# Will this change to a Trainium2 kernel pass its check?

The kernel runs 3 model parts in a row (bertl, mixerl, mpt1b) on the 8 cores of one Trainium2 chip. It is written with Tile and Bass and kept as a source tree under src/, which a build step joins into one file. The check builds it, runs it in the instruction-level simulator with the race detector on, and compares the outputs with a reference. The source before the change passes.

## The change

~~~diff
--- a/src/bertl/attention.py
+++ b/src/bertl/attention.py
@@ -58,12 +58,14 @@
         transpose_mix(k, self.mix, mixT, 1, 3)
         self.own = arena.sb("mixA", [P, CORES, PAIRS, RUN], BF16)
         releases = [mixerl_tokens.receive_channels(k), *ffn.receive(k)]
-        k.exchange.all_to_all((self.own, self.own[:]), (mixT, mixT[:]), "R p k S c -> S p R k c", releases)
+        self.arrival = k.exchange.all_to_all((self.own, self.own[:]), (mixT, mixT[:]), "R p k S c -> S p R k c", releases)
     def spread(self):
         nc, arena = self.k.nc, self.k.arena
         kept, rest = arena.sb("mixK", [P, KT, KEPT], BF16), arena.sb("mixR", [P, KT, REST], BF16)
         at = self.own[:].rearrange("p (b g) k c -> p b (g k) c", b=2)
+        self.arrival.wait(nc.vector, nc.scalar)
         nc.vector.tensor_copy(out=kept[:, :, :RUN], in_=at[:, 0])
         nc.vector.tensor_copy(out=kept[:, :, RUN:], in_=at[:, 1, :, : KEPT - RUN])
-        return kept, rest, nc.scalar.copy(out=rest[:], in_=at[:, 1, :, KEPT - RUN :])
+        nc.scalar.copy(out=rest[:], in_=at[:, 1, :, KEPT - RUN :])
+        return kept, rest
 
--- a/src/bertl/layer.py
+++ b/src/bertl/layer.py
@@ -4,23 +4,28 @@
 from src.bertl.ffn import Ffn
 from src.bertl.out import rows
 from src.common.arena import Banks
-def start(k, tables):
+from src.mixerl import tokens as mixerl_tokens
+from src.mpt1b import norm as mpt1b_norm
+def start(k):
     attention = Attention(k)
     attention.transposes()
     k.consts.make_columns(Banks(k.arena, [0, 1]))
     k.consts.scale_columns("bq", PAIRS, SCALE)
     attention.projections()
+    mpt1b_norm.prepare(k)
+    mixerl_tokens.prepare(k)
     attention.run()
-    k.stream.add_late()
+    k.stream.hold()
     parts = proj.begin(k)
-    k.warm.run(12, 0)
+    k.rows.spread(Banks(k.arena, (0, 1, 2, 3)))
+    k.warm.run(4, 0)
     hT, rest = proj.run(k, attention, parts)
     ffn = Ffn(k)
     ffn.share("kept", hT)
     ffn.up("kept", 0)
     ffn.share("rest", rest.to_features())
-    tables()
     ffn.up("kept", 1)
+    k.stream.issue(2)
     ffn.take_down()
     ffn.down_other("kept")
     total = ffn.down_own("kept", (0, 1))
--- a/src/bertl/out.py
+++ b/src/bertl/out.py
@@ -13,7 +13,7 @@
     halves = [slice(h * CHUNK, (h + 1) * CHUNK) for h in range(2)]
     stats.normalize(y[:count, halves[0]], total.half(0))
     stats.normalize_act(y[:count, halves[1]], total.half(1))
-    gain, bias = k.consts.rows["gm0"], k.consts.rows["bm0"]
+    gain, bias = k.rows["gm0"], k.rows["bm0"]
     for cols in halves:
         gain_bias_rows(k, y[:count, cols], y[:count, cols], gain[:count, cols], bias[:count, cols])
     return y, RowsOut(k, f"y0_{name}", count, D, k.outs[0], pieces)
--- a/src/bertl/plan.py
+++ b/src/bertl/plan.py
@@ -3,7 +3,7 @@
 from src.common.dims import D, KT
 from src.common.loads import deep_chunks, interleaved, wide_chunks
 from src.common.tokens import BLOCK, KEPT, REST
-SETS = (("kept", KEPT, "b.out"), ("rest", REST, "b.rest"))
+SETS = (("kept", KEPT, "b.down"), ("rest", REST, "b.rest"))
 BUFS = [
     *(Buf(f"xs{t}", D * 2, "b.load", "b.load") for t in range(TT)),
     Buf("xT", KT * BLOCK * 2, "b.load", "b.attn"),
@@ -25,10 +25,10 @@
     *(Buf(f"hid_{n}{i}", UNIT_TILES * t * 2, "b.proj", last) for n, t, last in SETS for i in range(2)),
     *(Buf(f"back_{n}", KT * t * 2, "b.proj", last) for n, t, last in SETS),
     *(Buf(f"{f}_{n}", KT * t * 2, "b.down", last) for n, t, last in SETS for f in ("forth", "zT")),
-    *(Buf(n, D * 2, "b.up", "b.rest") for n in ("gm0", "bm0")),
-    Buf("gb_rows", 4 * D * 2, "b.up", "b.up"),
+    *(Buf(n, D * 2, "b.proj", "b.rest") for n in ("gm0", "bm0")),
+    Buf("packed_rows", 4 * D * 2, "b.load", "b.proj"),
     Buf("y_kept", D * 2, "b.out", "m.up"),
-    Buf("y_rest", D * 2, "b.rest", "m.up"),
+    Buf("y_rest", D * 2, "m.join", "m.up"),
 ]
 def loads(k):
     ins = k.ins
--- a/src/bertl/proj.py
+++ b/src/bertl/proj.py
@@ -3,7 +3,7 @@
 from src.common.loads import ROWS
 from src.common.norm import RowStats
 from src.common.tokens import KEPT, REST
-from src.common.transpose import gain_bias_features, to_features
+from src.common.transpose import to_features
 HALVES = [slice(h * CHUNK, (h + 1) * CHUNK) for h in range(2)]
 class Part:
     def __init__(self, k, name, banks, places):
@@ -14,7 +14,7 @@
     def begin(self):
         k, rows, x = self.k, self.rows, self.k.take(f"x_{self.name}")
         for ps, cols in zip(self.ps, HALVES):
-            k.nc.tensor.matmul(ps[:rows], lhsT=k.consts.ones[0:1, :rows], rhs=k.consts.rows["bo"][0:1, cols], start=True, stop=False)
+            k.nc.tensor.matmul(ps[:rows], lhsT=k.consts.ones[0:1, :rows], rhs=k.consts.singles["bo"][0:1, cols], start=True, stop=False)
             k.nc.tensor.matmul(ps[:rows], lhsT=k.consts.ident[:rows, :rows], rhs=x[:rows, cols], start=False, stop=False)
     def project(self, mix, w):
         for ps, cols in zip(self.ps, HALVES):
@@ -38,8 +38,7 @@
 def run(k, attention, parts):
     w = [k.stream.take("wo0.0"), k.stream.take("wo0.1")]
     kept, rest = parts
-    mix_kept, mix_rest, copied = attention.spread()
-    k.stream.resume(copied)
+    mix_kept, mix_rest = attention.spread()
     kept.project(mix_kept, w)
     kept.normalize()
     rest.project(mix_rest, w)
--- /dev/null
+++ b/src/common/arrival.py
@@ -0,0 +1,7 @@
+class Arrival:
+    def __init__(self, sem, count, tile):
+        self.sem, self.count, self.tile = sem, count, tile
+    def wait(self, *engines):
+        for engine in engines:
+            engine.wait_ge(self.sem, engine.to_reg(self.count), synchronizes=[engine.lower_ap(self.tile[:])])
+
--- a/src/common/consts.py
+++ b/src/common/consts.py
@@ -18,7 +18,7 @@
 )
 class Consts:
     def __init__(self, k):
-        self.k, self.where, self.tables, self.rows = k, {}, [], {}
+        self.k, self.where, self.tables, self.singles = k, {}, [], {}
         nc, arena = k.nc, k.arena
         self.ident = arena.sb("ident", [P, P], BF16)
         masks.make_identity(nc, self.ident[:])
@@ -58,19 +58,8 @@
     def column(self, name, k=0):
         t, at = self.where[name]
         return self.tables[t][:, at + k : at + k + 1]
-    def load_row(self, name, source, partitions=P):
-        n = self.k.ins[source].shape[0]
-        tile = self.k.arena.sb(name, [partitions, n], BF16)
-        view = self.k.ins[source][:].unsqueeze(0).broadcast_to([partitions, n])
-        load(self.k, self.k.tc.alloc_semaphore(f"row_{name}"), tile, [(tile[:], view)])
-        self.rows[name] = tile
-    def load_spread_rows(self, names):
-        self.packed = self.k.arena.sb("gb_rows", [1, len(names), 1024], BF16)
-        pieces = [(self.packed[:, i, :], self.k.ins[source][:].unsqueeze(0)) for i, (_, source) in enumerate(names)]
-        load(self.k, self.k.tc.alloc_semaphore("gb_rows"), self.packed, pieces)
-        self.spread = [name for name, _ in names]
-    def spread_rows(self):
-        for i, name in enumerate(self.spread):
-            self.rows[name] = self.k.arena.sb(name, [P, 1024], BF16)
-            self.k.nc.gpsimd.partition_broadcast(self.rows[name][:], self.packed[:, i, :])
+    def load_single(self, name, source):
+        tile = self.k.arena.sb(name, [1, self.k.ins[source].shape[0]], BF16)
+        load(self.k, self.k.tc.alloc_semaphore(f"row_{name}"), tile, [(tile[:], self.k.ins[source][:].unsqueeze(0))])
+        self.singles[name] = tile
 
--- a/src/common/exchange.py
+++ b/src/common/exchange.py
@@ -1,4 +1,5 @@
-from src.common.dims import CORES
+from src.common.arrival import Arrival
+from src.common.dims import BF16, CORES, P
 ARRIVALS = 2 * CORES
 class Exchange:
     def __init__(self, k):
@@ -8,13 +9,18 @@
         arrived = tc.alloc_semaphore(f"arrived{self.count}", fresh=True)
         sent = tc.alloc_semaphore(f"sent{self.count}", fresh=True)
         self.count += 1
-        done = {(arrived, ARRIVALS): [out[0]], (sent, pool.remote_dma_broadcast_local_sem_inc): [src[0], *releases]}
-        with tc.tile_critical(done=done):
+        with tc.tile_critical(done={(sent, pool.remote_dma_broadcast_local_sem_inc): [src[0], out[0], *releases]}):
             if releases:
                 pool.clobber_nop([pool.lower_ap(t[:]) for t in releases])
             pool.remote_dma_broadcast_einops(out[1], src[1], remote_sem=arrived, local_sem=sent, **word)
+        return Arrival(arrived, ARRIVALS, out[0])
+    def open(self):
+        arena = self.k.arena
+        out, src = (arena.sb("opening", [P, CORES, 2], BF16, part=i * CORES * 4) for i in range(2))
+        self.k.nc.gpsimd.memset(src[:], 0.0)
+        self.all_to_all((out, out[:]), (src, src[:]), "R p S c -> S p R c")
     def all_to_all(self, out, src, pattern, releases=()):
-        self._broadcast(out, src, releases, rearrange=pattern)
+        return self._broadcast(out, src, releases, rearrange=pattern)
     def all_gather(self, out, src, pattern, releases=()):
-        self._broadcast(out, src, releases, repeat=pattern)
+        return self._broadcast(out, src, releases, repeat=pattern)
 
--- a/src/common/mlp.py
+++ b/src/common/mlp.py
@@ -25,8 +25,10 @@
         self.hid = [k.arena.sb(f"hid_{name}{i}", [P, units, self.tokens], BF16) for i in range(2)]
         self.back = k.arena.sb(f"back_{name}", [P, TILES, self.tokens], BF16)
     def swap(self):
-        self.k.pair.swap(self.other, self.hT, [self.back])
+        self.arrival = self.k.pair.swap(self.other, self.hT, [self.back])
     def up(self, which, chunks, bias, banks):
+        if which:
+            self.arrival.wait(self.k.nc.tensor)
         up(self.k, chunks, (self.hT, self.other)[which], self.hid[which], bias, banks)
     def down_other(self, chunks, banks):
         k = self.k
@@ -37,7 +39,7 @@
             else:
                 k.nc.vector.tensor_copy(out=part[:, m, :], in_=ps)
         down(k, chunks, self.hid[1], banks, copy)
-        k.pair.swap(self.back, part)
+        self.arrival = k.pair.swap(self.back, part)
     def down_own(self, chunks, banks, bias, sum_banks, residual=None):
         k = self.k
         out = k.arena.sb(f"zT_{self.name}", [P, TILES, self.tokens], BF16)
@@ -55,6 +57,7 @@
             total.add(out, m)
         return total
     def add_back(self, total):
+        self.arrival.wait(self.k.nc.tensor)
         for m in range(TILES):
             total.add(self.back, m, last=m % (TILES // 2) == TILES // 2 - 1)
 
--- a/src/common/pair.py
+++ b/src/common/pair.py
@@ -1,3 +1,4 @@
+from src.common.arrival import Arrival
 from src.common.cores import ARMS, rank_of, route
 ENGINES = 16
 class Pair:
@@ -8,10 +9,11 @@
         arrived = tc.alloc_semaphore(f"pair_arrived{self.count}", fresh=True)
         sent = tc.alloc_semaphore(f"pair_sent{self.count}", fresh=True)
         self.count += 1
-        with tc.tile_critical(done={(arrived, ENGINES): [out], (sent, ENGINES): [src, *releases]}):
+        with tc.tile_critical(done={(sent, ENGINES): [src, out, *releases]}):
             if releases:
                 pool.clobber_nop([pool.lower_ap(t[:]) for t in releases])
             for arm in pool.switch_core_id(n=ARMS):
                 pid, routing_id, mask = route(arm, rank_of(arm) ^ 1, ENGINES)
                 pool.remote_dma(out[:], src[:], arrived, sent, pid, routing_id, mask)
+        return Arrival(arrived, ENGINES, out)
 
--- a/src/common/root.py
+++ b/src/common/root.py
@@ -1,4 +1,5 @@
 from concourse import mybir
+from src.common.arrival import Arrival
 from src.common.cores import ARMS, rank_of, route
 from src.common.dims import CORES
 ENGINES = 8
@@ -17,8 +18,7 @@
         sync = self.k.nc.sync
         for arm in self.k.tc.SwitchCoreId([mybir.EngineType.SP], n=ARMS):
             if rank_of(arm) == 0:
-                whole = [sync.lower_ap(self.buffer[:])]
-                sync.wait_ge(self.arrived, sync.to_reg(CORES * ENGINES), synchronizes=whole)
+                Arrival(self.arrived, CORES * ENGINES, self.buffer).wait(sync)
                 for out, source in stores:
                     sync.dma_start(out=out, in_=source)
 
--- /dev/null
+++ b/src/common/rows.py
@@ -0,0 +1,24 @@
+from src.common.dims import BF16, CHUNK, F32, P
+from src.common.stream import load
+class Rows:
+    def __init__(self, k, sources):
+        self.k, self.sources, self.tiles = k, sources, {}
+    def load(self):
+        k = self.k
+        self.packed = k.arena.sb("packed_rows", [1, len(self.sources), 1024], BF16)
+        pieces = [(self.packed[:, i, :], k.ins[s][:].unsqueeze(0)) for i, s in enumerate(self.sources.values())]
+        load(k, k.tc.alloc_semaphore("packed_rows"), self.packed, pieces)
+    def spread(self, banks):
+        nc = self.k.nc
+        for i, name in enumerate(self.sources):
+            tile = self.tiles[name] = self.k.arena.sb(name, [P, 1024], BF16)
+            for h in range(2):
+                cols, ps = slice(h * CHUNK, (h + 1) * CHUNK), banks.tile([P, CHUNK], F32, "row")
+                nc.tensor.matmul(ps[:], lhsT=self.k.consts.ones[0:1, :], rhs=self.packed[:, i, cols], start=True, stop=True)
+                if h:
+                    nc.scalar.copy(out=tile[:, cols], in_=ps[:])
+                else:
+                    nc.vector.tensor_copy(out=tile[:, cols], in_=ps[:])
+    def __getitem__(self, name):
+        return self.tiles[name]
+
--- a/src/common/state.py
+++ b/src/common/state.py
@@ -10,6 +10,7 @@
     stream: object = None
     exchange: object = None
     pair: object = None
+    rows: object = None
     pid: object = None
     warm: object = None
     kept: dict = field(default_factory=dict)
--- a/src/common/stream.py
+++ b/src/common/stream.py
@@ -24,7 +24,8 @@
         self.used, self.tiles = deque(), {}
         self.issued = self.taken = 0
         self.held, self.gate = False, None
-    def issue(self, count=99):
+    def issue(self, count=99, after=None):
+        self.gate = after
         while count and self.free_slots and self.issued < len(self.loads):
             one, slot = self.loads[self.issued], self.free_slots.popleft()
             tile = self.k.arena.sb(f"ring{slot}", one.shape, BF16)
@@ -51,7 +52,4 @@
             self.issue()
     def hold(self):
         self.held = True
-    def resume(self, after=None):
-        self.held, self.gate = False, after
-        self.issue()
 
--- a/src/mixerl/channels.py
+++ b/src/mixerl/channels.py
@@ -5,11 +5,12 @@
 from src.common.tokens import KEPT
 from src.common.transpose import to_features
 from src.mixerl.tokens import EPS
-def join(k, y, t_in):
+def join(k, y, arrival):
     nc = k.nc
     x2 = k.arena.sb("x2", [KEPT, D], F32)
     stats = RowStats(k, KEPT, 2)
-    t, bias = t_in[:].rearrange("p r c -> p (r c)"), k.take("btd")
+    arrival.wait(nc.vector)
+    t, bias = arrival.tile[:].rearrange("p r c -> p (r c)"), k.take("btd")
     for half in range(2):
         cols = slice(half * CHUNK, (half + 1) * CHUNK)
         add = nc.vector.scalar_tensor_tensor(out=x2[:, cols], in0=t[:, cols], scalar=bias[:], in1=y[:KEPT, cols], op0=ALU.add, op1=ALU.add)
@@ -27,9 +28,10 @@
     nc = k.nc
     banks = Banks(k.arena, (2, 3, 4, 5, 6, 7))
     w = [k.stream.take(f"cup{u}.{a}") for u in range(2) for a in range(2)]
-    for which in range(2):
-        shared.up(which, w, "cup", banks)
-        fillers[which]()
+    shared.up(0, w, "cup", Banks(k.arena, (2, 3, 4, 5)))
+    fillers[0]()
+    shared.up(1, w, "cup", banks)
+    fillers[1]()
     k.stream.free(4)
     w = [k.stream.take(f"cdown{j}") for j in range(4)]
     shared.down_other(w, banks)
--- a/src/mixerl/layer.py
+++ b/src/mixerl/layer.py
@@ -2,8 +2,8 @@
 from src.common.outputs import RowsOut
 from src.common.tokens import KEPT, KEPT_PIECES
 from src.mixerl import channels, tokens
-def channel_mix(k, y, t_in, after_join, fillers):
-    x2, shared, first = channels.join(k, y, t_in)
+def channel_mix(k, y, arrival, after_join, fillers):
+    x2, shared, first = channels.join(k, y, arrival)
     after_join(first)
     y1, stats = channels.mlp(k, x2, shared, fillers)
     return y1, stats, RowsOut(k, "y1", KEPT, D, k.outs[1], KEPT_PIECES)
--- a/src/mixerl/plan.py
+++ b/src/mixerl/plan.py
@@ -4,10 +4,10 @@
 from src.common.stream import Load
 from src.common.tokens import KEPT, KEPT_PIECES, rows_of_all
 BUFS = [
-    *(Buf(n, D * 2, "b.up", "m.norm") for n in ("gt", "bt")),
-    Buf("btd", 2, "b.up", "m.join"),
-    Buf("wtd", 4 * 768 * 2, "b.up", "b.up"),
-    Buf("wtd_own", 4 * 768 * 2, "b.up", "m.tokens"),
+    *(Buf(n, D * 2, "b.proj", "m.norm") for n in ("gt", "bt")),
+    Buf("btd", 2, "b.load", "m.join"),
+    Buf("wtd", 4 * 768 * 2, "b.load", "b.attn"),
+    Buf("wtd_own", 4 * 768 * 2, "b.load", "m.tokens"),
     Buf("h0", D * 2, "m.norm", "m.tokens"),
     Buf("h0A", D * 2, "b.attn", "m.tokens"),
     Buf("gT", 4 * P * 2, "m.tokens", "m.tokens"),
--- a/src/mixerl/tokens.py
+++ b/src/mixerl/tokens.py
@@ -37,17 +37,19 @@
     stats.add(y[:KEPT])
     stats.finish(EPS)
     h = k.arena.sb("h0", [KEPT, D], BF16)
-    gain, bias = k.consts.rows["gt"], k.consts.rows["bt"]
+    gain, bias = k.rows["gt"], k.rows["bt"]
     for half in range(2):
         cols = slice(half * CHUNK, (half + 1) * CHUNK)
         stats.normalize(h[:, cols], y[:KEPT, cols])
         gain_bias_rows(k, h[:, cols], h[:, cols], gain[:KEPT, cols], bias[:KEPT, cols])
     out, t_in = k.take("h0A"), k.arena.sb("t_in", [KEPT, CORES, P], BF16)
-    k.exchange.all_to_all((out, out[:]), (h, h[:].rearrange("p (s c) -> p s c", s=CORES)), "R p S c -> S p R c", [t_in])
+    src = (h, h[:].rearrange("p (s c) -> p s c", s=CORES))
+    arrival = k.exchange.all_to_all((out, out[:]), src, "R p S c -> S p R c", [t_in])
     k.put(t_in=t_in)
-    return out
-def mix(k, h):
-    nc = k.nc
+    return arrival
+def mix(k, arrival):
+    nc, h = k.nc, arrival.tile
+    arrival.wait(nc.tensor)
     w = k.stream.take("wtu")
     gT = k.arena.sb("gT", [P, HT, P], BF16)
     banks = Banks(k.arena, [2, 3, 4, 5])
@@ -69,6 +71,6 @@
         else:
             nc.vector.tensor_copy(out=t_out[:, :4, :], in_=ps[:])
     t_in = k.take("t_in")
-    k.exchange.all_to_all((t_in, t_in[:]), (t_out, t_out[:]), "R p S c -> S p R c", [mpt1b_norm.receive_tokens(k), receive_other(k)])
-    return t_in
+    releases = [mpt1b_norm.receive_tokens(k), receive_other(k)]
+    return k.exchange.all_to_all((t_in, t_in[:]), (t_out, t_out[:]), "R p S c -> S p R c", releases)
 
--- a/src/mpt1b/layer.py
+++ b/src/mpt1b/layer.py
@@ -3,22 +3,26 @@
 from src.common.root import ToRoot
 from src.mpt1b import mlp, norm
 from src.mpt1b.plan import CHUNKS, TOKENS
+LAG = 2
 def run(k, y1, stats, folded, after_gather):
-    n = norm.gather(k, y1, stats)
-    after_gather(n)
+    arrival = norm.gather(k, y1, stats)
+    k.warm.run(12, 3)
+    after_gather(arrival)
+    arrival.wait(k.nc.tensor)
     banks = Banks(k.arena, (4, 5, 6, 7, 2, 3))
-    hid = mlp.up(k, folded.w, n, banks)
+    hid = mlp.up(k, folded.w, arrival.tile, banks)
     pick = k.take("pick")
     images = [ToRoot(k, f"y2_{c}", k.nc.dram_tensor(f"y2_image{c}", [TOKENS, CHUNK], BF16)) for c in range(CHUNKS)]
     w = [k.stream.take(f"tdown{j}") for j in range(4)]
     waiting = []
     for c in range(CHUNKS):
         waiting.append(mlp.down_chunk(k, c, w, hid, y1, pick, banks))
-        if c:
-            finish_chunk(k, c - 1, waiting[c - 1], images[c - 1])
-    finish_chunk(k, CHUNKS - 1, waiting[-1], images[-1])
-def finish_chunk(k, c, every, image):
-    y2 = mlp.reduce_chunk(k, c, every, c % 2)
+        if c >= LAG:
+            finish_chunk(k, c - LAG, waiting[c - LAG], images[c - LAG])
+    for c in range(CHUNKS - LAG, CHUNKS):
+        finish_chunk(k, c, waiting[c], images[c])
+def finish_chunk(k, c, arrival, image):
+    y2 = mlp.reduce_chunk(k, c, arrival, c % 2)
     image.send(image.buffer[:, :].rearrange("(t p) (s f) -> s p t f", p=P, s=CORES), y2, y2[:])
     image.stores([(k.outs[2][:, c * CHUNK : (c + 1) * CHUNK], image.buffer[:, :])])
 
--- a/src/mpt1b/mlp.py
+++ b/src/mpt1b/mlp.py
@@ -14,7 +14,7 @@
             self.w = [w[a] for a in sorted(w)]
         for t in tiles:
             lo, hi = (self.w[j // ROWS][:, j % ROWS, :] for j in (t, KT + t))
-            scaled = self.k.arena.sb("fold", [P, D], F32, part=t % 2 * 4 * D)
+            scaled = self.k.arena.sb("fold", [P, D], F32)
             nc.vector.tensor_scalar_mul(scaled[:], hi, column("gm", KT + t))
             nc.vector.scalar_tensor_tensor(out=lo, in0=lo, scalar=column("gm", t), in1=scaled[:], op0=ALU.mult, op1=ALU.add)
 def up(k, w, tokens, banks):
@@ -43,9 +43,10 @@
             k.nc.vector.tensor_copy(out=part[:, t, :], in_=ps[:])
     every = k.look("parts")[c]
     slices = part[:].rearrange("p t (s f) -> p t s f", s=CORES)
-    k.exchange.all_to_all((every, every[:]), (part, slices), "R p t S f -> S p R t f")
-    return every
-def reduce_chunk(k, c, every, bank):
+    return k.exchange.all_to_all((every, every[:]), (part, slices), "R p t S f -> S p R t f")
+def reduce_chunk(k, c, arrival, bank):
+    arrival.wait(k.nc.tensor)
+    every = arrival.tile
     ps = k.arena.ps(bank, [P, 2, SLICE], F32, "sum")
     accumulate(k, ps[:], [(k.consts.ident[:], every[:, r]) for r in range(CORES)])
     y2 = k.arena.sb(f"y2_{c}", [P, 2, SLICE], BF16)
--- a/src/mpt1b/norm.py
+++ b/src/mpt1b/norm.py
@@ -35,8 +35,6 @@
     nT = k.arena.sb("n3T", [P, KT, ODDS], BF16)
     nc.vector.tensor_copy(out=nT[:], in_=ps[:, :, 1 : 2 * ODDS : 2])
     every, parts = k.take("n3A"), [k.arena.sb(f"parts{c}", [P, CORES, 2, SLICE], BF16) for c in range(CHUNKS)]
-    k.exchange.all_gather((every, every[:]), (nT, nT[:]), "R p k c -> S p R k c", parts)
     k.put(parts=parts)
-    k.warm.run(14, 3)
-    return every
+    return k.exchange.all_gather((every, every[:]), (nT, nT[:]), "R p k c -> S p R k c", parts)
 
--- a/src/mpt1b/plan.py
+++ b/src/mpt1b/plan.py
@@ -8,12 +8,12 @@
 DOWN_ROWS = 2
 UP_ORDER = (0, 2, 1, 3)
 BUFS = [
-    Buf("pick", TOKENS * 2, "b.up", "t.down"),
-    Buf("pick_wide", TOKENS * 2 * 2, "b.up", "b.up"),
+    Buf("pick", TOKENS * 2, "b.load", "t.down"),
+    Buf("pick_wide", TOKENS * 2 * 2, "b.load", "b.load"),
     Buf("n3", D * 2, "t.norm", "t.norm"),
     Buf("n3T", KT * ODDS * 2, "t.norm", "t.norm"),
     Buf("n3A", KT * TOKENS * 2, "m.tokens", "t.up"),
-    Buf("fold", 2 * D * 4, "m.up", "m.down"),
+    Buf("fold", D * 4, "m.up", "m.down"),
     Buf("thid", KT * TOKENS * 2, "t.up", "t.down"),
     *(Buf(f"part{c}", 2 * CHUNK * 2, "t.down", "t.out") for c in range(CHUNKS)),
     *(Buf(f"parts{c}", 2 * CHUNK * 2, "t.norm", "t.out") for c in range(CHUNKS)),
--- a/src/schedule.py
+++ b/src/schedule.py
@@ -2,12 +2,13 @@
 from src.bertl import load_x
 from src.bertl import plan as bertl_plan
 from src.bertl.out import rows as bertl_rows
-from src.common.arena import Buf, open_arena
+from src.common.arena import Banks, Buf, open_arena
 from src.common.consts import Consts
 from src.common.dims import CHUNK_BYTES
 from src.common.exchange import Exchange
 from src.common.order import ENGINES
 from src.common.pair import Pair
+from src.common.rows import Rows
 from src.common.stages import STAGES
 from src.common.state import Kernel
 from src.common.stream import Stream
@@ -17,15 +18,16 @@
 from src.mixerl import plan as mixerl_plan
 from src.mixerl import tokens as mixerl_tokens
 from src.mpt1b import layer as mpt1b
-from src.mpt1b import norm as mpt1b_norm
 from src.mpt1b.mlp import Folded
 from src.mpt1b import plan as mpt1b_plan
-SLOTS, LATE_SLOTS = 12, 4
+SLOTS, LATE_SLOTS = 14, 4
+LATE_FROM = "b.out"
+ROWS = {"gm0": "bertl_g_m", "bm0": "bertl_b_m", "gt": "mixerl_g_t0", "bt": "mixerl_b_t0"}
 def common_bufs():
     first, last = STAGES[0], STAGES[-1]
     bufs = [Buf(f"ring{i}", CHUNK_BYTES, first, last) for i in range(SLOTS)]
-    bufs += [Buf(f"ring{SLOTS + i}", CHUNK_BYTES, "b.proj", last) for i in range(LATE_SLOTS)]
-    bufs += [Buf("ident", 256, first, last), Buf("ones", 256, first, last), Buf("zeros", 1024, first, last), Buf("col_rows", 512, first, first), Buf("minus_half", 4, first, last)]
+    bufs += [Buf(f"ring{SLOTS + i}", CHUNK_BYTES, LATE_FROM, last) for i in range(LATE_SLOTS)]
+    bufs += [Buf("ident", 256, first, last), Buf("ones", 256, first, last), Buf("zeros", 1024, first, last), Buf("opening", 64, first, last), Buf("col_rows", 512, first, first), Buf("minus_half", 4, first, last)]
     bufs += [Buf("col_table0", 512, first, last), Buf("col_table1", 512, first, last)]
     return bufs
 def run(tc, ins, outs):
@@ -38,45 +40,48 @@
         loads(k)
         layers(k)
 def loads(k):
-    k.consts = Consts(k)
+    k.consts, k.rows = Consts(k), Rows(k, ROWS)
     k.consts.load_columns()
-    k.pid = k.nc.sync.partition_id()
-    load_x.load_block(k, k.pid)
+    k.exchange.open()
+    pid = k.nc.sync.partition_id()
+    load_x.load_block(k, pid)
     k.stream.issue(3)
-    k.consts.load_row("bo", "bertl_b_o", 1)
-    load_x.load_own(k, k.pid)
+    k.consts.load_single("bo", "bertl_b_o")
+    k.rows.load()
+    load_x.load_own(k, pid)
+    k.stream.issue(6)
+    mixerl_tokens.load(k, pid)
     k.stream.issue()
-    k.stream.hold()
-def tables(k):
-    k.consts.load_spread_rows((("gm0", "bertl_g_m"), ("bm0", "bertl_b_m"), ("gt", "mixerl_g_t0"), ("bt", "mixerl_b_t0")))
-    mixerl_tokens.load(k, k.pid)
-    mpt1b_norm.prepare(k)
-    k.consts.spread_rows()
-    mixerl_tokens.prepare(k)
 def layers(k):
-    y, kept_out, ffn = bertl.start(k, lambda: tables(k))
-    k.stream.hold()
-    h = mixerl_tokens.scatter(k, y)
+    y, kept_out, ffn = bertl.start(k)
+    k.stream.add_late()
+    k.stream.issue(3)
+    arrival = mixerl_tokens.scatter(k, y)
     ffn.up("rest", 0)
     ffn.up("rest", 1)
     ffn.ups_done()
     ffn.down_other("rest")
-    t_in = mixerl_tokens.mix(k, h)
-    total = ffn.down_own("rest", (0, 1))
+    arrival = mixerl_tokens.mix(k, arrival)
+    total = ffn.down_own("rest", (6, 7), Banks(k.arena, (2, 3, 4, 5)))
     ffn.add_back("rest", total)
     k.stream.free(4)
-    y_rest, rest_out = bertl_rows(k, "rest", total)
+    arrival.wait(k.nc.gpsimd)
+    kept_out.send(y, y[:KEPT, :])
     def after_join(join):
-        k.stream.resume(join)
-        kept_out.send(y, y[:KEPT, :])
+        k.stream.issue(4, join)
+        y_rest, rest_out = bertl_rows(k, "rest", total)
         rest_out.send(y_rest, y_rest[:REST, :])
         kept_out.store()
         rest_out.store()
+        k.stream.issue(2)
     folded = Folded(k)
     fillers = [lambda: folded.fold(range(4)), lambda: folded.fold(range(4, 8))]
-    y1, stats, y1_out = mixerl.channel_mix(k, y, t_in, after_join, fillers)
-    def after_gather(n):
+    y1, stats, y1_out = mixerl.channel_mix(k, y, arrival, after_join, fillers)
+    def after_gather(arrival):
+        arrival.wait(k.nc.gpsimd)
         y1_out.send(y1, y1[:, :])
+        arrival.wait(k.nc.sync)
+        k.stream.issue()
         y1_out.store()
     mpt1b.run(k, y1, stats, folded, after_gather)
 
~~~

## Review

Nothing has been printed yet beyond the change itself, which moves arrival waits out of tile_critical and moves buffers between stages. How does src/common/arena.py place each Buf, and what happens when two buffers live in overlapping stages, or a tile is asked for a part?

~~~text
$ cat -n src/common/arena.py | sed -n '1,59p'
1	from contextlib import contextmanager
2	from dataclasses import dataclass
3	import concourse.bass as bass
4	from src.common.dims import BANK, P
5	ALIGN = 64
6	SBUF_BYTES = 192 * 1024
7	@dataclass(frozen=True)
8	class Buf:
9	    name: str
10	    bytes: int
11	    first: str
12	    last: str
13	def pack(bufs, stages, limit=SBUF_BYTES):
14	    order = {s: i for i, s in enumerate(stages)}
15	    placed, offsets = [], {}
16	    for b in sorted(bufs, key=lambda b: (-(order[b.last] - order[b.first]), -b.bytes)):
17	        lo, hi = order[b.first], order[b.last]
18	        assert lo <= hi, b
19	        size = -(-b.bytes // ALIGN) * ALIGN
20	        taken = sorted((o, o + n) for o, n, f, l in placed if f <= hi and lo <= l)
21	        at = 0
22	        for start, end in taken:
23	            if at + size <= start:
24	                break
25	            at = max(at, end)
26	        assert at + size <= limit, f"SBUF plan is full: {b} at {at}; {report(placed, stages)}"
27	        assert b.name not in offsets, b.name
28	        placed.append((at, size, lo, hi))
29	        offsets[b.name] = at
30	    return offsets
31	def report(placed, stages):
32	    return {s: sum(n for _, n, f, l in placed if f <= i <= l) for i, s in enumerate(stages)}
33	class Arena:
34	    def __init__(self, sbuf, psum, bufs, stages):
35	        self.sbuf, self.psum = sbuf, psum
36	        self.sizes = {b.name: b.bytes for b in bufs}
37	        self.offsets = pack(bufs, stages)
38	        self.top = max(self.offsets[n] + self.sizes[n] for n in self.sizes)
39	    def sb(self, name, shape, dtype, part=0):
40	        size = 1
41	        for n in shape[1:]:
42	            size *= n
43	        size *= 4 if "32" in str(dtype) else 2
44	        assert part + size <= self.sizes[name], (name, part + size, self.sizes[name])
45	        return self.sbuf.tile(list(shape), dtype, offset=self.offsets[name] + part, name=name)
46	    def ps(self, bank, shape, dtype, name="ps"):
47	        return self.psum.tile(list(shape), dtype, offset=bank * BANK, name=f"{name}{bank}")
48	class Banks:
49	    def __init__(self, arena, banks, step=1):
50	        self.arena, self.banks, self.step, self.at = arena, banks, step, 0
51	    def tile(self, shape, dtype, name="ps"):
52	        bank = self.banks[self.at % len(self.banks)]
53	        self.at += 1
54	        return self.arena.ps(bank, shape, dtype, name)
55	@contextmanager
56	def open_arena(tc, bufs, stages):
57	    with tc.tile_pool(name="arena", bufs=1) as sbuf:
58	        with tc.tile_pool(name="banks", bufs=1, space=bass.MemoryType.PSUM) as psum:
59	            yield Arena(sbuf, psum, bufs, stages)
~~~

Arena.pack keeps buffers apart just where stage intervals overlap, by first fit; sb hands out offset plus part. Which stages and intervals does src/bertl/plan.py give?

~~~text
$ cat -n src/bertl/plan.py | sed -n '1,36p'
1	from src.bertl.config import HEADS, HV, TT, UNIT_TILES
2	from src.common.arena import Buf
3	from src.common.dims import D, KT
4	from src.common.loads import deep_chunks, interleaved, wide_chunks
5	from src.common.tokens import BLOCK, KEPT, REST
6	SETS = (("kept", KEPT, "b.out"), ("rest", REST, "b.rest"))
7	BUFS = [
8	    *(Buf(f"xs{t}", D * 2, "b.load", "b.load") for t in range(TT)),
9	    Buf("xT", KT * BLOCK * 2, "b.load", "b.attn"),
10	    *(Buf(f"{n}{i}", BLOCK * 2, "b.load", "b.attn") for n in ("qe", "qo", "ke", "ko") for i in range(2)),
11	    Buf("v", TT * HEADS * HV * 2, "b.load", "b.attn"),
12	    *(Buf(f"pt{i}", TT * BLOCK * 2, "b.attn", "b.attn") for i in range(2)),
13	    Buf("mix", TT * 256 * 2, "b.qkv", "b.attn"),
14	    Buf("mixT", 2 * BLOCK * 2, "b.attn", "b.proj"),
15	    Buf("mixA", 2 * BLOCK * 2, "b.load", "b.proj"),
16	    Buf("mixK", KT * KEPT * 2, "b.proj", "b.proj"),
17	    Buf("mixR", KT * REST * 2, "b.proj", "b.proj"),
18	    Buf("x_kept", D * 2, "b.load", "b.proj"),
19	    Buf("x_rest", D * 2, "b.load", "b.proj"),
20	    Buf("bo", D * 2, "b.load", "b.proj"),
21	    Buf("n_kept", D * 2, "b.proj", "b.proj"),
22	    Buf("n_rest", D * 2, "b.proj", "b.up"),
23	    *(Buf(f"hT_{n}", KT * t * 2, "b.proj", last) for n, t, last in SETS),
24	    *(Buf(f"other_{n}", KT * t * 2, "b.attn", last) for n, t, last in SETS),
25	    *(Buf(f"hid_{n}{i}", UNIT_TILES * t * 2, "b.proj", last) for n, t, last in SETS for i in range(2)),
26	    *(Buf(f"back_{n}", KT * t * 2, "b.proj", last) for n, t, last in SETS),
27	    *(Buf(f"{f}_{n}", KT * t * 2, "b.down", last) for n, t, last in SETS for f in ("forth", "zT")),
28	    *(Buf(n, D * 2, "b.up", "b.rest") for n in ("gm0", "bm0")),
29	    Buf("gb_rows", 4 * D * 2, "b.up", "b.up"),
30	    Buf("y_kept", D * 2, "b.out", "m.up"),
31	    Buf("y_rest", D * 2, "b.rest", "m.up"),
32	]
33	def loads(k):
34	    ins = k.ins
35	    first = [interleaved(f"w{n}", ins[f"bertl_w_{n}"]) for n in ("k", "q", "v")]
36	    return first + wide_chunks("wo", ins["bertl_w_o"]) + wide_chunks("wup", ins["bertl_w_up"]) + deep_chunks("wdown", ins["bertl_w_down"])
~~~

plan.py shows hT, other, hid, back, forth and zT ending at b.out for kept; the change ends them at b.down. What stands in stages.py, which fixes the order?

~~~text
$ grep -rnE . src/common/stages.py
1:STAGES = (
2:    "b.load",
3:    "b.qkv",
4:    "b.attn",
5:    "b.proj",
6:    "b.up",
7:    "b.down",
8:    "b.out",
9:    "m.norm",
10:    "b.late",
11:    "m.tokens",
12:    "b.rest",
13:    "m.join",
14:    "m.up",
15:    "m.down",
16:    "t.norm",
17:    "t.up",
18:    "t.down",
19:    "t.out",
20:)
~~~

stages.py lists 18 stages, from b.load to t.out, with b.down before b.out. Which buffers does src/mixerl/plan.py add, with which last stages?

~~~text
$ cat -n src/mixerl/plan.py | sed -n '1,36p'
1	from src.common.arena import Buf
2	from src.common.dims import CHUNK, CORES, D, KT, P
3	from src.common.loads import deep_chunks, wide_chunks
4	from src.common.stream import Load
5	from src.common.tokens import KEPT, KEPT_PIECES, rows_of_all
6	BUFS = [
7	    *(Buf(n, D * 2, "b.up", "m.norm") for n in ("gt", "bt")),
8	    Buf("btd", 2, "b.up", "m.join"),
9	    Buf("wtd", 4 * 768 * 2, "b.up", "b.up"),
10	    Buf("wtd_own", 4 * 768 * 2, "b.up", "m.tokens"),
11	    Buf("h0", D * 2, "m.norm", "m.tokens"),
12	    Buf("h0A", D * 2, "b.attn", "m.tokens"),
13	    Buf("gT", 4 * P * 2, "m.tokens", "m.tokens"),
14	    Buf("t_out", D * 2, "m.tokens", "m.join"),
15	    Buf("t_in", D * 2, "m.norm", "m.join"),
16	    Buf("x2", D * 4, "m.join", "m.down"),
17	    Buf("n2", D * 2, "m.join", "m.join"),
18	    Buf("h2T", KT * KEPT * 2, "m.join", "m.up"),
19	    Buf("h2_other", KT * KEPT * 2, "m.tokens", "m.up"),
20	    *(Buf(f"hid_mixer{i}", 16 * KEPT * 2, "m.join", "m.down") for i in range(2)),
21	    Buf("back_mixer", KT * KEPT * 2, "m.join", "m.down"),
22	    Buf("forth_mixer", KT * KEPT * 2, "m.down", "m.down"),
23	    Buf("zT_mixer", KT * KEPT * 2, "m.down", "m.down"),
24	    Buf("y1", D * 2, "m.down", "t.down"),
25	]
26	def loads(k):
27	    ins = k.ins
28	    wtu = ins["mixerl_w_tu0"]
29	    pieces = tuple(
30	        ((slice(first, first + n),), rows_of_all(wtu, n, base).rearrange("s i f -> i s f")) for first, n, base in KEPT_PIECES
31	    )
32	    return (
33	        [Load("wtu", (KEPT, CORES, CHUNK), pieces)]
34	        + wide_chunks("cup", ins["mixerl_w_c0up"])
35	        + deep_chunks("cdown", ins["mixerl_w_c0down"])
36	    )
~~~

Hazards so far: gm0 and bm0 end at b.rest yet rows for rest moves after the join; banks 6 and 7 hold total. What do join and mlp in channels.py use?

~~~text
$ cat -n src/mixerl/channels.py | sed -n '1,45p'
1	from src.common.arena import Banks
2	from src.common.dims import ALU, BF16, CHUNK, D, F32, KT, P
3	from src.common.mlp import Shared
4	from src.common.norm import RowStats
5	from src.common.tokens import KEPT
6	from src.common.transpose import to_features
7	from src.mixerl.tokens import EPS
8	def join(k, y, t_in):
9	    nc = k.nc
10	    x2 = k.arena.sb("x2", [KEPT, D], F32)
11	    stats = RowStats(k, KEPT, 2)
12	    t, bias = t_in[:].rearrange("p r c -> p (r c)"), k.take("btd")
13	    for half in range(2):
14	        cols = slice(half * CHUNK, (half + 1) * CHUNK)
15	        add = nc.vector.scalar_tensor_tensor(out=x2[:, cols], in0=t[:, cols], scalar=bias[:], in1=y[:KEPT, cols], op0=ALU.add, op1=ALU.add)
16	        stats.add(x2[:, cols])
17	    stats.finish(EPS, shift=True)
18	    n = k.arena.sb("n2", [KEPT, D], BF16)
19	    stats.normalize(n[:, :CHUNK], x2[:, :CHUNK])
20	    stats.normalize_act(n[:, CHUNK:], x2[:, CHUNK:])
21	    hT = k.arena.sb("h2T", [P, KT, KEPT], BF16)
22	    to_features(k, hT, n, KEPT, (0, 1), "gc", "bc")
23	    shared = Shared(k, "mixer", hT, k.take("h2_other"), 16, act_only=True)
24	    shared.swap()
25	    return x2, shared, add
26	def mlp(k, x2, shared, fillers):
27	    nc = k.nc
28	    banks = Banks(k.arena, (2, 3, 4, 5, 6, 7))
29	    w = [k.stream.take(f"cup{u}.{a}") for u in range(2) for a in range(2)]
30	    for which in range(2):
31	        shared.up(which, w, "cup", banks)
32	        fillers[which]()
33	    k.stream.free(4)
34	    w = [k.stream.take(f"cdown{j}") for j in range(4)]
35	    shared.down_other(w, banks)
36	    total = shared.down_own(w, banks, "cdown", (0, 1))
37	    shared.add_back(total)
38	    k.stream.free(4)
39	    y1 = k.arena.sb("y1", [KEPT, D], BF16)
40	    stats = RowStats(k, KEPT, 2)
41	    for h in range(2):
42	        cols = slice(h * CHUNK, (h + 1) * CHUNK)
43	        nc.vector.tensor_tensor(out=y1[:, cols], in0=x2[:, cols], in1=total.half(h), op=ALU.add)
44	        stats.add(y1[:, cols])
45	    return y1, stats
~~~

channels.py shows join on banks 0 and 1; mlp hands banks 2 to 7 to up, down_other and down_own, and 0 and 1 to down_own for its sums. With up(0) kept to 2 to 5 by the change, total in banks 6 and 7 is met by up(1), emitted after rows for rest. Which pages of docs/ explain offset, release, reuse and later use of a tile whose bytes a newer tile takes?

~~~text
$ grep -rnE 'offset=|release|deadlock|overlap' docs
(library or docs, not printed)
~~~

The docs grep pointed to docs/trainium-docs/programming-models/02-tile.md lines 48 to 54, on tile offsets. What waits does Tile add there for an overlapped tile?

~~~text
$ cat -n docs/trainium-docs/programming-models/02-tile.md | sed -n '28,100p'
(library or docs, not printed)
~~~

02-tile.md says that a tile's first write waits for the last use of tiles written earlier on its bytes. By first fit back_mixer, clobbered on Pool in the swap of join, lies on gm0 and bm0. On which engines does src/ run gain_bias_rows and RowStats?

~~~text
$ grep -rnE 'nc\.gpsimd|pool\.|gain_bias_rows|def rows|class TokenSum|ENGINES|nc = self.k.nc, |engine=' src
src/mpt1b/norm.py:10:    pid = nc.gpsimd.partition_id()
src/mpt1b/norm.py:14:        nc.gpsimd.memset(wide[:], 0.0)
src/mpt1b/norm.py:20:            nc.gpsimd.affine_select(out=wide[:], in_=wide[:], compare_op=op, fill=fill, base=at, pattern=[[step, room + span]], channel_multiplier=channel)
src/mpt1b/norm.py:21:        nc.gpsimd.tensor_copy(out=pick[:, base : base + span], in_=wide[:, bass.ds(room - pid * n, span)])
src/bertl/qkv.py:19:        k.nc.gpsimd.memset(bufs["qo", p][0:HD, :], 0.0)
src/bertl/qkv.py:20:        k.nc.gpsimd.memset(bufs["ko", p][0:HD, :], 0.0)
src/bertl/qkv.py:21:        k.nc.gpsimd.memset(bufs["ko", p][0:1, :], 1.0)
src/bertl/qkv.py:22:        k.nc.gpsimd.memset(bufs["ke", p][HD : HD + 1, :], 1.0)
src/bertl/qkv.py:40:        k.nc.gpsimd.memset(self.v[:, :, :, HD : HD + 1], 1.0)
src/bertl/out.py:3:from src.common.norm import RowStats, gain_bias_rows
src/bertl/out.py:6:def rows(k, name, total):
src/bertl/out.py:18:        gain_bias_rows(k, y[:count, cols], y[:count, cols], gain[:count, cols], bias[:count, cols])
src/schedule.py:9:from src.common.order import ENGINES
src/schedule.py:34:    with open_arena(tc, bufs, STAGES) as arena, tc.tile_pool(name="scratch", bufs=4) as scratch, tc.manual_schedule(engines=ENGINES):
src/common/tokens.py:12:def rows_of_all(rows, n, base):
src/common/tokens.py:14:def rows_of_one(rows, n, base, core):
src/common/transpose.py:17:class TokenSum:
src/common/norm.py:19:        nc.gpsimd.tensor_tensor(out=self.rstd[:], in0=self.rstd[:], in1=self.k.consts.minus_half[: self.rows], op=ALU.pow)
src/common/norm.py:26:def gain_bias_rows(k, out, x, gain, bias, eng=None):
src/common/warm.py:6:        k.nc.gpsimd.memset(self.zeros[:], 0.0)
src/common/stream.py:12:def load(k, sem, tile, pieces, engine=None, after=None):
src/common/order.py:2:ENGINES = {
src/common/root.py:4:ENGINES = 8
src/common/root.py:11:        pool = self.k.nc.gpsimd
src/common/root.py:12:        with self.k.tc.tile_critical(done={(self.sent, ENGINES): [tile, self.buffer[:]]}):
src/common/root.py:13:            for arm in pool.switch_core_id(n=ARMS):
src/common/root.py:14:                pid, routing_id, mask = route(arm, 0, ENGINES)
src/common/root.py:15:                pool.remote_dma(slots[rank_of(arm)], source, self.arrived, self.sent, pid, routing_id, mask)
src/common/root.py:21:                sync.wait_ge(self.arrived, sync.to_reg(CORES * ENGINES), synchronizes=whole)
src/common/consts.py:28:        nc.gpsimd.memset(self.minus_half[:], -0.5)
src/common/consts.py:75:            self.k.nc.gpsimd.partition_broadcast(self.rows[name][:], self.packed[:, i, :])
src/common/exchange.py:7:        tc, pool = self.k.tc, self.k.nc.gpsimd
src/common/exchange.py:11:        done = {(arrived, ARRIVALS): [out[0]], (sent, pool.remote_dma_broadcast_local_sem_inc): [src[0], *releases]}
src/common/exchange.py:14:                pool.clobber_nop([pool.lower_ap(t[:]) for t in releases])
src/common/exchange.py:15:            pool.remote_dma_broadcast_einops(out[1], src[1], remote_sem=arrived, local_sem=sent, **word)
src/common/pair.py:2:ENGINES = 16
src/common/pair.py:7:        tc, pool = self.k.tc, self.k.nc.gpsimd
src/common/pair.py:11:        with tc.tile_critical(done={(arrived, ENGINES): [out], (sent, ENGINES): [src, *releases]}):
src/common/pair.py:13:                pool.clobber_nop([pool.lower_ap(t[:]) for t in releases])
src/common/pair.py:14:            for arm in pool.switch_core_id(n=ARMS):
(45 lines in all)
~~~

norm.py line 19 is a gpsimd pow. First fit gives gm0 161984 to 164032, bm0 to 166080, back_mixer 162944 to 164480. In which method of RowStats does that pow stand, and which engine runs gain_bias_rows?

~~~text
$ cat -n src/common/norm.py | sed -n '1,29p'
1	from src.common.dims import ACT, ALU, F32
2	STATS_MAX = 512
3	class RowStats:
4	    def __init__(self, k, rows, pieces, tag="ln"):
5	        self.k, self.rows, self.at = k, rows, 0
6	        self.raw = k.scratch.tile([rows, pieces, k.nc.vector.BN_STATS_DIM], F32, name=f"{tag}_raw")
7	        self.both = k.scratch.tile([rows, k.nc.vector.BN_AGGR_DIM], F32, name=f"{tag}_aggr")
8	        self.rstd = k.scratch.tile([rows, 1], F32, name=f"{tag}_rstd")
9	        self.shift = k.scratch.tile([rows, 1], F32, name=f"{tag}_shift")
10	    def add(self, x):
11	        for i in range(0, x.shape[1], STATS_MAX):
12	            self.k.nc.vector.bn_stats(out=self.raw[:, self.at, :], in_=x[:, i : i + STATS_MAX])
13	            self.at += 1
14	    def finish(self, eps, shift=False):
15	        nc = self.k.nc
16	        nc.vector.bn_aggr(out=self.both[:], in_=self.raw[:])
17	        self.mean = self.both[:, 0:1]
18	        nc.vector.tensor_scalar(out=self.rstd[:], in0=self.both[:, 1:2], scalar1=eps, scalar2=0.0, op0=ALU.add, op1=ALU.add)
19	        nc.gpsimd.tensor_tensor(out=self.rstd[:], in0=self.rstd[:], in1=self.k.consts.minus_half[: self.rows], op=ALU.pow)
20	        if shift:
21	            nc.vector.scalar_tensor_tensor(out=self.shift[:], in0=self.mean, scalar=-1.0, in1=self.rstd[:], op0=ALU.mult, op1=ALU.mult)
22	    def normalize(self, out, x):
23	        self.k.nc.vector.tensor_scalar(out=out, in0=x, scalar1=self.mean, scalar2=self.rstd[:], op0=ALU.subtract, op1=ALU.mult)
24	    def normalize_act(self, out, x):
25	        self.k.nc.scalar.activation(out=out, in_=x, func=ACT.Identity, scale=self.rstd[:], bias=self.shift[:])
26	def gain_bias_rows(k, out, x, gain, bias, eng=None):
27	    eng = eng or k.nc.vector
28	    eng.tensor_tensor(out=out, in0=x, in1=gain, op=ALU.mult)
29	    eng.tensor_tensor(out=out, in0=out, in1=bias, op=ALU.add)
~~~

The pow stands in finish on gpsimd, and gain_bias_rows runs on vector. In src/bertl/out.py, does rows call finish, and read gm0 and bm0 after the normalization, so that the last use of gm0 follows a Pool instruction of the rest part?

~~~text
$ cat -n src/bertl/out.py | sed -n '1,19p'
1	from src.bertl.config import EPS
2	from src.common.dims import BF16, CHUNK, D, P
3	from src.common.norm import RowStats, gain_bias_rows
4	from src.common.outputs import RowsOut
5	from src.common.tokens import KEPT, KEPT_PIECES, REST, REST_PIECES
6	def rows(k, name, total):
7	    count, pieces = {"kept": (KEPT, KEPT_PIECES), "rest": (REST, REST_PIECES)}[name]
8	    stats = RowStats(k, count, 2)
9	    for h in range(2):
10	        stats.add(total.half(h))
11	    stats.finish(EPS, shift=True)
12	    y = k.arena.sb(f"y_{name}", [P, D], BF16)
13	    halves = [slice(h * CHUNK, (h + 1) * CHUNK) for h in range(2)]
14	    stats.normalize(y[:count, halves[0]], total.half(0))
15	    stats.normalize_act(y[:count, halves[1]], total.half(1))
16	    gain, bias = k.consts.rows["gm0"], k.consts.rows["bm0"]
17	    for cols in halves:
18	        gain_bias_rows(k, y[:count, cols], y[:count, cols], gain[:count, cols], bias[:count, cols])
19	    return y, RowsOut(k, f"y0_{name}", count, D, k.outs[0], pieces)
~~~

out.py fixes the chain from pow to the reads of gm0 and bm0. Does src/common/order.py put Pool, that is gpsimd, among the engines of manual_schedule, so that Pool keeps the order in which the source emits?

~~~text
$ cat -n src/common/order.py | sed -n '1,19p'
1	from concourse import mybir
2	ENGINES = {
3	    mybir.EngineType.PE,
4	    mybir.EngineType.Activation,
5	    mybir.EngineType.DVE,
6	    mybir.EngineType.Pool,
7	    mybir.EngineType.SP,
8	}
9	def emit(*units):
10	    for u in units:
11	        u()
12	def weave(main, filler, every=1, first=0):
13	    filler = list(filler)
14	    for i, unit in enumerate(main):
15	        unit()
16	        if i >= first and (i - first) % every == every - 1 and filler:
17	            filler.pop(0)()
18	    for unit in filler:
19	        unit()
~~~

order.py gives the engines, and mixerl/layer.py in the change orders join and after_join. Does docs/ say that under manual_schedule the order of one engine is fixed, or that Tile departs from it to avoid a wait cycle?

~~~text
$ grep -rnE manual_schedule docs/trainium-docs/programming-models/02-tile.md
(library or docs, not printed)
~~~

02-tile.md lines 184 to 194 say that listed engines keep the written order, Tile adding every data wait; n2 at 164480 to 166528 also lies on bm0. The hazard that weighs most is rows for rest after the join, with gm0 and bm0 still ending at b.rest. Does the check report a cycle of waits?

## Verdict

1. The change moves bertl_rows("rest") into after_join, which mixerl/layer.py line 7 calls after channels.join. gm0 and bm0 still end at b.rest, although out.py lines 16 to 18 now read them after the join begins.
2. Before, those reads were emitted ahead of join, so m.join tiles could take the bytes.
3. Arena.pack's first fit with the changed list: bases and rings end at 117376, pick at 117888, late rings 150656, btd 150720, wtd_own 156864, other_rest 157888, hid_rest 161984; gm0 to 164032, bm0 to 166080. At m.join, back_mixer gets 162944 to 164480 and n2 gets 164480 to 166528.
4. 02-tile.md line 48: a tile's first write waits for the last use of tiles written earlier on its bytes. n2 is first written by DVE in join (channels.py line 19, norm.py line 23); bm0's last use is a later DVE add (norm.py line 29). order.py lists DVE, and line 184 keeps written order, so DVE waits on itself.
5. Pool likewise: back_mixer, taken in the swap of join, lies on gm0 and bm0, whose readers need the later Pool pow (norm.py line 19).
6. Closed: join uses banks 0 and 1, while total holds 6 and 7.
7. Open: fresh-semaphore handling in lib/ and the unwaited opening exchange, both unread; they weigh less. A deadlock is expected.

Forecast: deadlock.

## The check

~~~text
tile_stack_bertl_mixerl_mpt1b.py: 42 modules, 1397 lines
E   concourse.bass_interp.DeadlockException: Deadlock detected!
E   Tile n2_7646 (needed by I-7647, InstTensorScalarPtr from src/common/norm.py:23) is waiting for a slot of tag 'offset=164480 bytes=2048 bufs=1 align_bytes=32' of pool 'arena' (bufs=1); live tiles on the bytes of that tag's free slots: bm0_913.
E   If tiles on the same bytes must be live at the same time, give one of them other bytes, for example with offset= or a larger ring window.
Core 0 deadlocked waiting for tile slot n2_7646 (space=SB, bytes=262144, tag=Some("offset=164480 bytes=2048 bufs=1 align_bytes=32_arena_95")) in I-7647
Core 0 deadlocked waiting for tile slot n2_7646 (space=SB, bytes=262144, tag=Some("offset=164480 bytes=2048 bufs=1 align_bytes=32_arena_95")) in I-7648
(cores stuck: [0]; every core's waits and its program are in check.log)
1 failed
~~~

## Finding the cause

The check did report the cycle: n2 waits for the slot at offset 164480, where bm0 is live. By src/bertl/plan.py gm0 and bm0 end at b.rest, while out.py reads them after the join. With gm0 and bm0 kept through m.join, does the build order all instructions and does the check pass?

The message says n2, first written from src/common/norm.py line 23, waits for a slot at offset 164480 of 2048 bytes, and that bm0 is live on it. The change moved bertl_rows("rest") from ahead of channel_mix into after_join, so src/bertl/out.py reads gm0 and bm0 after channels.join has been emitted. The line of the change in src/bertl/plan.py still ends both at b.rest, one stage before m.join, and Arena.pack lays n2, an m.join buffer, partly on bm0. DVE keeps the written order: its normalize into n2 needs bm0's last use, and that use is a later DVE add in gain_bias_rows. By the same plan back_mixer lies on both rows, and Pool's clobber would likely meet a similar cycle, through the later Pool pow; the message does not show it.

~~~diff
--- a/src/bertl/plan.py
+++ b/src/bertl/plan.py
@@ -25,7 +25,7 @@
     *(Buf(f"hid_{n}{i}", UNIT_TILES * t * 2, "b.proj", last) for n, t, last in SETS for i in range(2)),
     *(Buf(f"back_{n}", KT * t * 2, "b.proj", last) for n, t, last in SETS),
     *(Buf(f"{f}_{n}", KT * t * 2, "b.down", last) for n, t, last in SETS for f in ("forth", "zT")),
-    *(Buf(n, D * 2, "b.proj", "b.rest") for n in ("gm0", "bm0")),
+    *(Buf(n, D * 2, "b.proj", "m.join") for n in ("gm0", "bm0")),
     Buf("packed_rows", 4 * D * 2, "b.load", "b.proj"),
     Buf("y_kept", D * 2, "b.out", "m.up"),
     Buf("y_rest", D * 2, "m.join", "m.up"),
~~~

Arena.pack likely still fits, with n2 moved to the bytes of h0 and back_mixer to bytes of h0A and hT_rest, whose last uses are emitted before the join. The build then finds no cycle, and the check likely passes; fresh-semaphore handling and the opening exchange remain unread.

~~~text
tile_stack_bertl_mixerl_mpt1b.py: 42 modules, 1397 lines
E   concourse.bass_interp.WorkerRaceCondition: Worker process crashed during simulation: 2 (exit code 1), 3 (exit code 1), 4 (exit code 1), 5 (exit code 1), 6 (exit code 1), 7 (exit code 1), 8 (exit code 1)
E   Worker 2 raised bass_rust.SemaphoreRace: Pool (I-35850) clears semaphore 120:arrived0 from 16 to 0 but is not ordered after these increments of it, which may then land after it:
E     core 1 (I-138) (incremented it to 2)
E     core 5 (I-138) (incremented it to 4)
E     core 7 (I-138) (incremented it to 6)
E     core 4 (I-138) (incremented it to 8)
E     core 3 (I-138) (incremented it to 10)
E     core 6 (I-138) (incremented it to 12)
E     core 0 (I-138) (incremented it to 14)
E     core 2 (I-138) (incremented it to 16)
E   (The other workers' errors are in this exception's `raised`, and on stderr.)
1 failed
~~~

The build now orders all instructions, and the run stops at the clear of arrived0, whose increments at I-138 no wait follows; Exchange.open drops the Arrival that all_to_all returns. Do the other workers' errors in check.log name arrived0 as well, or a second semaphore or memory?

~~~text
$ grep -rnE 'raised bass_rust|SemaphoreRace:|RaceCondition:|potentially|uninitialized' check.log
30:bass_rust.SemaphoreRace: Pool (I-35850) clears semaphore 120:arrived0 from 16 to 0 but is not ordered after these increments of it, which may then land after it:
52:bass_rust.SemaphoreRace: Pool (I-35850) clears semaphore 120:arrived0 from 16 to 0 but is not ordered after these increments of it, which may then land after it:
74:bass_rust.SemaphoreRace: Pool (I-35850) clears semaphore 120:arrived0 from 16 to 0 but is not ordered after these increments of it, which may then land after it:
96:bass_rust.SemaphoreRace: Pool (I-35850) clears semaphore 120:arrived0 from 16 to 0 but is not ordered after these increments of it, which may then land after it:
118:bass_rust.SemaphoreRace: Pool (I-35850) clears semaphore 120:arrived0 from 16 to 0 but is not ordered after these increments of it, which may then land after it:
140:bass_rust.SemaphoreRace: Pool (I-35850) clears semaphore 120:arrived0 from 16 to 0 but is not ordered after these increments of it, which may then land after it:
162:bass_rust.SemaphoreRace: Pool (I-35850) clears semaphore 120:arrived0 from 16 to 0 but is not ordered after these increments of it, which may then land after it:
184:E   concourse.bass_interp.WorkerRaceCondition: Worker process crashed during simulation: 2 (exit code 1), 3 (exit code 1), 4 (exit code 1), 5 (exit code 1), 6 (exit code 1), 7 (exit code 1), 8 (exit code 1)
185:E   Worker 2 raised bass_rust.SemaphoreRace: Pool (I-35850) clears semaphore 120:arrived0 from 16 to 0 but is not ordered after these increments of it, which may then land after it:
~~~

check.log answered which names were raised. Which lines of src/ hold an Arrival and wait on it, and which call to all_to_all, all_gather or swap has a return value that nothing keeps?

~~~text
$ grep -rnE 'all_to_all\(|all_gather\(|pair\.swap\(|\.wait\(|Arrival\(|exchange\.open' src
src/mpt1b/norm.py:39:    return k.exchange.all_gather((every, every[:]), (nT, nT[:]), "R p k c -> S p R k c", parts)
src/mpt1b/layer.py:11:    arrival.wait(k.nc.tensor)
src/mpt1b/mlp.py:46:    return k.exchange.all_to_all((every, every[:]), (part, slices), "R p t S f -> S p R t f")
src/mpt1b/mlp.py:48:    arrival.wait(k.nc.tensor)
src/bertl/attention.py:61:        self.arrival = k.exchange.all_to_all((self.own, self.own[:]), (mixT, mixT[:]), "R p k S c -> S p R k c", releases)
src/bertl/attention.py:66:        self.arrival.wait(nc.vector, nc.scalar)
src/schedule.py:45:    k.exchange.open()
src/schedule.py:68:    arrival.wait(k.nc.gpsimd)
src/schedule.py:81:        arrival.wait(k.nc.gpsimd)
src/schedule.py:83:        arrival.wait(k.nc.sync)
src/common/mlp.py:28:        self.arrival = self.k.pair.swap(self.other, self.hT, [self.back])
src/common/mlp.py:31:            self.arrival.wait(self.k.nc.tensor)
src/common/mlp.py:42:        self.arrival = k.pair.swap(self.back, part)
src/common/mlp.py:60:        self.arrival.wait(self.k.nc.tensor)
src/common/root.py:21:                Arrival(self.arrived, CORES * ENGINES, self.buffer).wait(sync)
src/common/exchange.py:16:        return Arrival(arrived, ARRIVALS, out[0])
src/common/exchange.py:21:        self.all_to_all((out, out[:]), (src, src[:]), "R p S c -> S p R c")
src/common/exchange.py:22:    def all_to_all(self, out, src, pattern, releases=()):
src/common/exchange.py:24:    def all_gather(self, out, src, pattern, releases=()):
src/common/pair.py:18:        return Arrival(arrived, ENGINES, out)
src/mixerl/tokens.py:47:    arrival = k.exchange.all_to_all((out, out[:]), src, "R p S c -> S p R c", [t_in])
src/mixerl/tokens.py:52:    arrival.wait(nc.tensor)
src/mixerl/tokens.py:75:    return k.exchange.all_to_all((t_in, t_in[:]), (t_out, t_out[:]), "R p S c -> S p R c", releases)
src/mixerl/channels.py:12:    arrival.wait(nc.vector)
~~~

All seven errors in check.log name arrived0, and the list of waits shows none for Exchange.open, whose Arrival at exchange.py line 21 is dropped. Pool clears the semaphore at the end. Does a wait on gpsimd behind the send of mixA order that clear after all increments and let the check pass?

The message names arrived0: Pool clears it from 16 to 0 at I-35850, not ordered after the eight increments of I-138, one by each core. Exchange.open, added by the change, is the first caller of _broadcast, so count 0 gives arrived0. The change took (arrived, ARRIVALS) out of the done map in src/common/exchange.py and left the wait to the Arrival that is returned, but line 21 drops it and the grep over src/ shows no wait for it. The reads of mixA and later tiles wait on other semaphores. Keeping the Arrival and waiting on gpsimd behind attention.run(), where Pool has already been given the mixA exchange, orders the clear without delaying that send.

~~~diff
--- a/src/bertl/layer.py
+++ b/src/bertl/layer.py
@@ -15,6 +15,7 @@
     mpt1b_norm.prepare(k)
     mixerl_tokens.prepare(k)
     attention.run()
+    k.exchange.opening.wait(k.nc.gpsimd)
     k.stream.hold()
     parts = proj.begin(k)
     k.rows.spread(Banks(k.arena, (0, 1, 2, 3)))
--- a/src/common/exchange.py
+++ b/src/common/exchange.py
@@ -18,7 +18,7 @@
         arena = self.k.arena
         out, src = (arena.sb("opening", [P, CORES, 2], BF16, part=i * CORES * 4) for i in range(2))
         self.k.nc.gpsimd.memset(src[:], 0.0)
-        self.all_to_all((out, out[:]), (src, src[:]), "R p S c -> S p R c")
+        self.opening = self.all_to_all((out, out[:]), (src, src[:]), "R p S c -> S p R c")
     def all_to_all(self, out, src, pattern, releases=()):
         return self._broadcast(out, src, releases, rearrange=pattern)
     def all_gather(self, out, src, pattern, releases=()):
~~~

The wait for 16 on arrived0 comes before Pool's clear in Pool's order, so the semaphore race on arrived0 should be gone. All seven errors named this semaphore, so the check likely passes; an access behind it that the run had not reached stays possible.

~~~text
tile_stack_bertl_mixerl_mpt1b.py: 42 modules, 1398 lines
Relative error of output 0 in the simulator: 4.709e-03
Relative error of output 1 in the simulator: 5.954e-03
Relative error of output 2 in the simulator: 6.782e-03
1 passed
~~~

The fix was run again with one part left out at a time (lines of the changed kernel):
- src/bertl/layer.py:18: needed; without it: E   concourse.bass_interp.WorkerRaceCondition: Worker process crashed during simulation: 2 (exit code 1), 3 (exit code 1), 4 (exit code 1), 5 (exit code 1), 6 (exit code 1), 7 (exit code 1), 8 (exit c
- src/bertl/plan.py:28: needed; without it: E   concourse.bass_interp.DeadlockException: Deadlock detected!
- src/common/exchange.py:21: needed; without it: E   AttributeError: 'common_exchange__Exchange' object has no attribute 'opening'

## Why

The change emits bertl_rows("rest") after channels.join, while src/bertl/plan.py still ended gm0 and bm0 at b.rest. Arena.pack laid n2, an m.join tile, partly on bm0, so DVE's normalize into n2 waited for bm0's last use, a later DVE add. The build reported n2 waiting on live bm0; extending both rows to m.join removed that deadlock. Whether Pool's clobber was stuck too is not isolated.

The first try slipped in leaving Exchange.open's dropped Arrival unwaited: Pool's clear of arrived0 was not ordered after the increments, and that run raised SemaphoreRace. Keeping the Arrival and waiting on gpsimd passed.

In these runs, gm0 and bm0 kept through the stage of their last emitted read, and each exchange arrival listed in a done map or waited for, went with a pass; leaving out the longer interval or the opening wait failed.

Read before the verdict: src/common/arena.py:1-59, src/bertl/plan.py:1-36, src/mixerl/plan.py:1-36, src/mixerl/channels.py:1-45, docs/trainium-docs/programming-models/02-tile.md:28-100, src/common/norm.py:1-29, src/bertl/out.py:1-19, src/common/order.py:1-19.
